# Will this change to a Trainium2 kernel pass its check?

The kernel runs 3 model parts in a row (siglip, confl, internlm) on the 8 cores of one Trainium2 chip. It is written with Tile and Bass and kept as a source tree under src/, which a build step joins into one file. The check builds it, runs it in the instruction-level simulator with the race detector on, and compares the outputs with a reference. The source before the change passes.

## The change

~~~diff
--- a/src/common/plan.py
+++ b/src/common/plan.py
@@ -42,7 +42,7 @@
                 ("iP", F, 128, 2, 128), ("iPb", BF, 128, 2, 128), ("idiag", BF, 128, 2, 128), ("iPT", BF, 128, 128, 2), ("mixI", BF, 128, 256))
 def weights():
     yield chain(86272, 94464, ("normS", BF, 128, 4, 288), ("normL", BF, 128, 8, 256))
-    yield chain(94880, 128480, ("sw_qkv", BF, 128, 3, 9, 144), ("sw_o", BF, 72, 2, 1152), ("sw_up", BF, 128, 9, 538), ("sw_down", BF, 128, 5, 1152))
+    yield chain(94880, 128480, ("sw_qkv", BF, 128, 3, 9, 144), ("sw_o", BF, 128, 2, 1152), ("sw_up", BF, 128, 9, 538), ("sw_down", BF, 128, 5, 1152))
     yield chain(94464, 102656, ("v0", BF, 128, 32, 128))
     yield chain(102656, 110848, ("iw_o", BF, 128, 2, 2048))
     yield chain(112096, 128480, ("v2", BF, 128, 32, 128), ("v3", BF, 128, 32, 128))
--- a/src/common/sems.py
+++ b/src/common/sems.py
@@ -1,4 +1,4 @@
-LOCAL = """up_pe up_act dn_pe dn_act dn_dve at_s at_m at_e at_p at_t
+LOCAL = """zero up_pe up_act dn_pe dn_act dn_dve at_s at_m at_e at_p at_t
 at_c at_v at_x con_pool con_dve col_act fin fin1 fin2 res_in
 vec_in2 vec_in3 n1_dve n1_pe n1_evd n1_act qk_pe qk_dve qk_act v_pe
 v_act v_dve res_pe res_act vec_in cst_dve vec_pe vec_dve rot_pe rot_dve
--- a/src/confl/attn.py
+++ b/src/confl/attn.py
@@ -5,8 +5,8 @@
     nc.tensor.wait_ge(s.rot_dve, 8)
     nc.tensor.wait_ge(s.rot_act, 4)
     rows = lambda hd: slice(64 * hd, 64 * hd + 64)
-    q = lambda hd, t: a["qT"][rows(hd), 0, t * 128 : t * 128 + 128]
-    k = lambda hd: a["kT"][rows(hd), 0, :]
+    q = lambda hd, t: a["qT"][:, hd, t * 128 : t * 128 + 128]
+    k = lambda hd: a["kT"][:, 0, :]
     v = lambda c, hd: a["V"][:, c, hd * DH : hd * DH + DH]
     mix = lambda hd, h: a["mixT"][rows(hd), 0, h * 256 : h * 256 + 256]
     out = lambda h: project(nc, a, s, stream, h, outs, tuple(x + h * y for x, y in zip(pieces, (4, 2, 2))))
--- a/src/confl/qkv.py
+++ b/src/confl/qkv.py
@@ -34,6 +34,10 @@
     for u in range(2):
         x = t.transpose(a.b16(VT, 256)[:, u * 128 : u * 128 + 128], a["vraw"][:, h, u * 128 : u * 128 + 128], a["ident"][:, :])
     x.then_inc(s.rot_pe, 1)
+def clear(nc, a, s):
+    nc.vector.wait_ge(s.at_s, 8)
+    nc.vector.memset(a["qT"][64:128, 0, :], 0.0)
+    nc.vector.memset(a["qT"][0:64, 1, :], 0.0)
 def rotate(nc, a, s, h):
     v, cols = nc.vector, slice(h * 256, h * 256 + 256)
     for i, (raw, dst) in enumerate(((a["qraw"], a["qT"]), (a["kraw"], a["kT"]))):
@@ -42,7 +46,11 @@
         v.tensor_tensor(t1, a.f32(SWAP[i], 256), a["sinT"][:, cols], ALU.mult)
         v.tensor_tensor(raw[:, cols], raw[:, cols], a["cosT"][:, cols], ALU.mult)
         v.drain()
-        v.tensor_tensor(dst[:, 0, cols], raw[:, cols], t1, ALU.add).then_inc(s.rot_dve, 1)
+        if i:
+            v.tensor_tensor(dst[:, 0, cols], raw[:, cols], t1, ALU.add).then_inc(s.rot_dve, 1)
+        else:
+            v.tensor_tensor(dst[0:64, 0, cols], raw[0:64, cols], t1[0:64, :], ALU.add)
+            v.tensor_tensor(dst[64:128, 1, cols], raw[64:128, cols], t1[64:128, :], ALU.add).then_inc(s.rot_dve, 1)
     nc.scalar.wait_ge(s.rot_pe, 6 * h + 6)
     nc.scalar.copy(a["V"][:, 2 * h : 2 * h + 2, 0:128], a.b16(VT, 256).rearrange("p (u e) -> p u e", u=2)).then_inc(s.rot_act, 1)
 
--- a/src/prologue.py
+++ b/src/prologue.py
@@ -1,7 +1,7 @@
 from src.common import consts, vectors
 from src.confl import plan as cplan
 from src.internlm import plan as iplan
-from src.siglip import entry
+from src.siglip import entry, qkv
 from src.siglip import plan as splan
 def first(nc, a, s, stream, ins, vs, vc, vt):
     splan.vectors(vs, ins)
@@ -9,7 +9,7 @@
     splan.load(nc, a, stream, ins)
     consts.make(nc, a, s)
     nc.sync.wait_ge(*stream.at(splan.WV))
-    splan.load_rest(nc, a, stream, ins)
+    splan.load_rest(nc, a, s, stream, ins)
     pid = nc.sync.partition_id()
     cplan.load(nc, a, stream, ins, pid)
     cplan.vectors(vc, vt, ins, pid)
@@ -22,6 +22,7 @@
     nc.scalar.wait_ge(s.vec_pe, 1)
     nc.scalar.copy(a["biasA"][:, :], ps[:, 0:9])
     nc.scalar.copy(a["gainA"][:, :], ps[:, 9:18]).then_inc(s.col_act, 1)
+    qkv.clear(nc, a, s)
     entry.residual_load(nc, a, s, ins, nc.gpsimd.partition_id())
     nc.tensor.wait_ge(s.col_act, 1)
     vectors.columns(nc, a, vs, a["rowS"], ps, loaded, s.vec_pe, slice(18, None))
--- a/src/schedule.py
+++ b/src/schedule.py
@@ -48,6 +48,7 @@
     sff.up(nc, a, s, stream, 0, up_bias, {0: lambda: schain.settle(nc, a, s, 1), 1: lambda: own.launch(nc, a, s, 1, 0, 288)})
     prologue.columns(nc, a, s, vt, vc)
     tables.expand(nc, a, s, stream, a["taps"])
+    cqkv.clear(nc, a, s)
     sff.down(nc, a, s, stream, 0, {})
     sff.up(nc, a, s, stream, 1, up_bias, {2: lambda: take(0), 4: lambda: go(0, 1, 0)})
     sff.down(nc, a, s, stream, 1, {1: lambda: out(0, 1)})
--- a/src/siglip/attn.py
+++ b/src/siglip/attn.py
@@ -2,8 +2,8 @@
 from src.siglip import plan
 from src.siglip.config import D, DH
 def run(nc, a, s, stream):
-    q = lambda hd, t: a["qT"][0:DH, hd, t * 128 : t * 128 + 128]
-    k = lambda hd: a["kT"][0:DH, hd, :]
+    q = lambda hd, t: a["qT"][:, hd, t * 128 : t * 128 + 128]
+    k = lambda hd: a["kT"][:, hd, :]
     v = lambda c, hd: a["V"][:, c, hd * DH : hd * DH + DH]
     mix = lambda hd, h: a["mixT"][0:DH, hd, h * 256 : h * 256 + 256]
     bias = lambda hd: a["qkvb"][0:DH, 4 + hd : 5 + hd]
@@ -24,7 +24,7 @@
     for h in range(2):
         own.prepare(nc, a, h, a["normS"][:, 0, :])
 def project(nc, a, s, stream, h):
-    lhs = lambda m, u: a["mixT"][0:DH, m, h * 256 + u * 128 : h * 256 + u * 128 + 128]
+    lhs = lambda m, u: a["mixT"][:, m, h * 256 + u * 128 : h * 256 + u * 128 + 128]
     ready = [(s.at_x, 2 * h + 1), (s.at_x, 2 * h + 2)]
-    mlp.down(nc, a, s, h, (6 * h, 3 * h, 3 * h), D, lhs, [DH, DH], a["sw_o"], ready, stream.at(plan.WO), True, {})
+    mlp.down(nc, a, s, h, (6 * h, 3 * h, 3 * h), D, lhs, [128, 128], a["sw_o"], ready, stream.at(plan.WO), True, {})
 
--- a/src/siglip/plan.py
+++ b/src/siglip/plan.py
@@ -17,10 +17,11 @@
         stream.load(nc.sync, X0 + t, a["xnat"][:, t, :], x[:, t, :])
     for i, n in enumerate(("w_q", "w_k", "w_v")):
         stream.load(nc.sync, WQ + i, a["sw_qkv"][:, i, :, :], rows(g(n), 9))
-def load_rest(nc, a, stream, ins):
+def load_rest(nc, a, s, stream, ins):
     g = lambda n: ins[f"siglip_{n}"]
     put = lambda i, out, in_: stream.load(nc.sync, i, out, in_)
-    put(WO, a["sw_o"][:, :, :], g("w_o").rearrange("(h p) n -> p h n", p=DH))
+    nc.sync.wait_ge(s.zero, 1)
+    put(WO, a["sw_o"][0:DH, :, :], g("w_o").rearrange("(h p) n -> p h n", p=DH))
     put(UP, a["sw_up"][:, :, :], rows(g("w_up"), 9))
     put(DOWN, a["sw_down"][:, 0:4, :], rows(g("w_down")[0:512, :], 4))
     put(DOWN_T, a["sw_down"][0:26, 4, :], g("w_down")[512:538, :])
--- a/src/siglip/qkv.py
+++ b/src/siglip/qkv.py
@@ -4,6 +4,11 @@
 ALU = mybir.AluOpType
 ACT = mybir.ActivationFunctionType
 BANKS = (4, 7, 5, 6)
+def clear(nc, a, s):
+    nc.gpsimd.wait_ge(s.vec_pe, 2)
+    for n in ("sw_o", "qT", "kT", "mixT"):
+        x = nc.gpsimd.memset(a[n][64:128, :, :], 0.0)
+    x.then_inc(s.zero, 1)
 def fold(nc, a, s, stream):
     t, w, ps, bias = nc.tensor, a["sw_qkv"], a.f32(0, 6), a["biasA"]
     t.wait_ge(s.col_act, 1)
@@ -41,6 +46,8 @@
         x.then_inc(s.qk_pe, 1)
 def keep(nc, a, s):
     nc.vector.wait_ge(s.fold_dve, 1)
+    for eng in (nc.vector, nc.scalar, nc.tensor):
+        eng.wait_ge(s.zero, 1)
     for g in range(4):
         i, hd = g // 2, g % 2
         ps, b = a.f32(BANKS[g])[0:DH, :], a["qkvb"][0:DH, g : g + 1]
~~~

## Review

The change adds a clear on gpsimd that zeroes the upper halves of sw_o, qT, kT and mixT, and a second clear on the vector engine for confl. This read of the plan is to find out where those tensors lie and which tensors share their bytes.

~~~text
$ cat -n src/common/plan.py | sed -n '1,80p'
1	from concourse import mybir
2	BF, F = mybir.dt.bfloat16, mybir.dt.float32
3	SLAB = 208896
4	def chain(o, end, *items):
5	    out = {}
6	    for name, dtype, *shape in items:
7	        n = 4 if dtype == F else 2
8	        for s in shape[1:]:
9	            n *= s
10	        out[name] = (o, shape, dtype)
11	        o += -(-n // 32) * 32
12	    assert o <= end, (items[0][0], o, end)
13	    return out
14	def constants():
15	    yield chain(0, 2176, ("ident", BF, 128, 128), ("sel", BF, 128, 2, 32), ("gsum", F, 128, 128), ("selg", BF, 4, 128),
16	                ("perm", BF, 128, 128), ("fold", F, 128, 32), ("ident32", F, 128, 128), ("junk", F, 128, 8))
17	    yield chain(2176, 11072, ("biasA", BF, 128, 9), ("gainA", F, 128, 9), ("colC", BF, 128, 96), ("vecS", F, 128, 64),
18	                ("vecC", F, 128, 96), ("taps", F, 128, 15), ("brow", BF, 4, 8, 288), ("qkvb", F, 128, 6), ("biasL", BF, 128, 4, 256))
19	def owner():
20	    both = lambda name, dtype, n: ((name + "0", dtype, 128, n), (name + "1", dtype, 128, n))
21	    yield chain(11072, 22528, ("xown", F, 128, 2, 288), *both("xn", BF, 288), *both("tmp", F, 288), ("normO", BF, 128, 2, 256),
22	                *both("hsend", BF, 288), ("st", F, 128, 2, 6), ("mv", F, 128, 2, 2), ("tot", F, 128, 2, 4), ("nw", F, 128, 2, 2, 4),
23	                *both("y0_", BF, 288), *both("y1_", BF, 256), ("y2", BF, 128, 256))
24	def exchange():
25	    both = lambda name, *shape: ((name + "0", BF, *shape), (name + "1", BF, *shape))
26	    yield chain(22528, 55296, *both("hall", 128, 8, 288), *both("part", 128, 2, 1152), *both("recv", 128, 2, 1152), *both("hid", 128, 5, 256))
27	    yield chain(22528, 50176, ("h1", BF, 128, 9, 512), ("xnat", BF, 128, 4, 1152), ("xn1_0", BF, 128, 1152), ("xn1_1", BF, 128, 1152),
28	                ("st1", F, 128, 4, 3, 6), ("mv1", F, 128, 4, 2), ("nx1", F, 128, 2, 2), ("nw1", F, 128, 2, 2, 2), ("x64", BF, 64, 1152))
29	    yield chain(50176, 55296, ("y2all", BF, 128, 8, 256))
30	def scratch():
31	    yield chain(55296, 67776, ("qT", BF, 128, 2, 512), ("kT", BF, 128, 2, 512), ("V", BF, 128, 4, 144), ("P", BF, 128, 3, 512),
32	                ("PT", BF, 128, 2, 512), ("mixT", BF, 128, 2, 512), ("sm", F, 128, 4, 4))
33	    yield chain(55296, 67776, ("rowS", BF, 1, 5632))
34	    yield chain(67776, 86272, ("cs", BF, 128, 2, 4, 32), ("cexp", BF, 128, 8, 128), ("cosT", BF, 128, 512), ("sinT", BF, 128, 512),
35	                ("swap", BF, 128, 128), ("diag", BF, 128, 15, 128), ("uT", BF, 128, 526), ("qraw", BF, 128, 512), ("kraw", BF, 128, 512),
36	                ("vraw", BF, 128, 2, 256), ("rt", F, 128, 2, 256), ("sig", F, 128, 2, 256), ("cst", F, 128, 4, 6), ("cmv", F, 128, 4, 2),
37	                ("csq", F, 128, 2, 4), ("ctot", F, 128, 2, 4), ("cstall", F, 128, 8, 8), ("cn", BF, 128, 4, 128))
38	    yield chain(68288, 70336, ("inverse", BF, 128, 3, 128))
39	    yield chain(77536, 86272, ("rowL", BF, 4, 10, 256))
40	    yield chain(67776, 86272, ("hI", BF, 128, 8, 128), ("it1", F, 128, 384), ("it2", F, 128, 384), ("rot", F, 128, 384), ("vN", BF, 128, 128),
41	                ("snew", F, 128, 2), ("qb", BF, 128, 256), ("qI", BF, 128, 128, 2), ("sT", F, 128, 256), ("im", F, 128, 4), ("isum", F, 128, 8),
42	                ("iP", F, 128, 2, 128), ("iPb", BF, 128, 2, 128), ("idiag", BF, 128, 2, 128), ("iPT", BF, 128, 128, 2), ("mixI", BF, 128, 256))
43	def weights():
44	    yield chain(86272, 94464, ("normS", BF, 128, 4, 288), ("normL", BF, 128, 8, 256))
45	    yield chain(94880, 128480, ("sw_qkv", BF, 128, 3, 9, 144), ("sw_o", BF, 72, 2, 1152), ("sw_up", BF, 128, 9, 538), ("sw_down", BF, 128, 5, 1152))
46	    yield chain(94464, 102656, ("v0", BF, 128, 32, 128))
47	    yield chain(102656, 110848, ("iw_o", BF, 128, 2, 2048))
48	    yield chain(112096, 128480, ("v2", BF, 128, 32, 128), ("v3", BF, 128, 32, 128))
49	    yield chain(128480, 175584, ("cw_f1up", BF, 128, 8, 512), ("cw_f1down", BF, 128, 4, 1024), ("cw_qkv", BF, 128, 3, 8, 128), ("cw_o", BF, 128, 1, 1024),
50	                ("cw_pw1", BF, 128, 2, 8, 128), ("cw_pw2", BF, 128, 1, 1024), ("cw_f2up", BF, 128, 8, 512), ("cw_f2down", BF, 128, 4, 1024))
51	    yield chain(128480, 144864, ("iw_qkv", BF, 128, 16, 512))
52	    yield chain(144864, 153056, ("v1", BF, 128, 32, 128))
53	    yield chain(175584, SLAB, ("kTc", BF, 128, 128, 128), ("ics", BF, 128, 2, 64))
54	    yield chain(191968, 208352, ("rowT", BF, 1, 1920), ("sg_qkv", BF, 128, 3, 9, 144))
55	def tables():
56	    for part in (constants, owner, exchange, scratch, weights):
57	        yield from part()
~~~

The plan lines answer the placement question: qT, kT, V, P, PT, mixT and sm form the chain at 55296, and rowS (one partition, 5632 elements) starts at the same byte; sw_o lies in the chain at 94880. This read is to find out the order of the kernel around the confl clear.

~~~text
$ cat -n src/schedule.py | sed -n '1,80p'
1	from concourse import mybir
2	from src import prologue
3	from src.common import outputs, own, plan, vectors
4	from src.common.arena import Arena
5	from src.common.sems import Sems
6	from src.common.stream import Stream
7	from src.common.warm import table, warm
8	from src.confl import attn, chain, conv, ff, tables
9	from src.confl import plan as cplan
10	from src.confl import qkv as cqkv
11	from src.internlm import keys, mix, scores, spread
12	from src.internlm import plan as iplan
13	from src.internlm import qkv as iqkv
14	from src.siglip import attn as sattn
15	from src.siglip import chain as schain
16	from src.siglip import ff as sff
17	from src.siglip import start
18	ACT = mybir.ActivationFunctionType
19	BF = mybir.dt.bfloat16
20	TAIL = """junk hI it1 it2 rot vN snew qb qI sT im isum iP iPb idiag iPT hall1 ident ident32 ics iw_qkv kTc xown
21	recv0 sel st mv tot nw tmp0 normO gsum y1_0 y1_1"""
22	LAST = "vN idiag iPT v0 v1 v2 v3 mixI iw_o part0 recv0 perm y1_1 sel y2 y2all"
23	LATER = "y2 y2all mixI y1_0 hI it1 it2 rot vN snew qb qI sT im isum iP iPb idiag iPT".split()
24	def blocks(nc, a, s, stream, vs, vc, vt, full):
25	    S, C = (lambda n: a["vecS"][:, vs.col[n] :]), (lambda n: a["vecC"][:, vc.col[n] :])
26	    C1 = lambda n: C(n)[:, 0:1]
27	    key = lambda c: keys.chunk(nc, a, s, stream, c, (4, 7))
28	    got = lambda h, k, factor: chain.collect(nc, a, s, h, k, factor)
29	    take = lambda h: chain.handover(nc, a, s, h, 1, 288)
30	    go = lambda h, k, n: chain.settle(nc, a, s, h, k, n)
31	    out = lambda h, k: own.launch(nc, a, s, h, k, 256)
32	    def finish():
33	        vectors.keep(nc, a.f32(7, vs.w), a["vecS"][:, 0 : vs.w], (s.vec_pe, 2), s.vec_dve)
34	        for eng in (nc.scalar, nc.vector, nc.tensor):
35	            eng.wait_ge(s.vec_dve, 1)
36	    start.run(nc, a, s, stream, S("b_q"), finish)
37	    sattn.run(nc, a, s, stream)
38	    table(nc, a, ACT.Gelu_apprx_tanh, 0)
39	    schain.collect(nc, a, s, 0)
40	    schain.settle(nc, a, s, 0)
41	    own.launch(nc, a, s, 0, 0, 288)
42	    nc.tensor.wait_ge(s.at_x, 4)
43	    tables.norms(nc, a, s, stream)
44	    nc.vector.wait_ge(s.tab_act, 11)
45	    nc.tensor.wait_ge(s.tab_act, 11)
46	    schain.collect(nc, a, s, 1)
47	    up_bias = a["vecS"][:, vs.col["b_up"] : vs.col["b_up"] + 4], S("b_up_t")
48	    sff.up(nc, a, s, stream, 0, up_bias, {0: lambda: schain.settle(nc, a, s, 1), 1: lambda: own.launch(nc, a, s, 1, 0, 288)})
49	    prologue.columns(nc, a, s, vt, vc)
50	    tables.expand(nc, a, s, stream, a["taps"])
51	    sff.down(nc, a, s, stream, 0, {})
52	    sff.up(nc, a, s, stream, 1, up_bias, {2: lambda: take(0), 4: lambda: go(0, 1, 0)})
53	    sff.down(nc, a, s, stream, 1, {1: lambda: out(0, 1)})
54	    table(nc, a, ACT.Silu, 1)
55	    tables.turn(nc, a, s)
56	    up1 = lambda h, hooks: ff.up(nc, a, s, stream, h, "f1", 10 + 4 * h, 2, C("b_f1up"), cplan.F1UP, hooks)
57	    down1 = lambda h, hooks: ff.down(nc, a, s, stream, h, "f1", 10 + 4 * h, (24 + 4 * h, 18 + 4 * h, 6), cplan.F1DOWN, hooks)
58	    up1(0, {2: lambda: take(1), 3: lambda: go(1, 1, 0)})
59	    down1(0, {0: lambda: out(1, 1)})
60	    nc.tensor.wait_ge(s.tab_dve, 3)
61	    key(0)
62	    up1(1, {1: lambda: got(0, 2, 0.5), 2: lambda: go(0, 2, 1), 3: lambda: own.launch(nc, a, s, 0, 2, 256, False)})
63	    down1(1, {})
64	    cqkv.project(nc, a, s, stream, 0, 3, (26, 6), C1, {1: lambda: got(1, 2, 0.5), 2: lambda: go(1, 2, 1)})
65	    out(1, 2)
66	    cqkv.rotate(nc, a, s, 0)
67	    cqkv.project(nc, a, s, stream, 1, 3, (26, 6), C1)
68	    table(nc, a, ACT.Exp, 2)
69	    cqkv.rotate(nc, a, s, 1)
70	    for h in range(2):
71	        outputs.send(nc, s, full[0], a[f"y0_{h}"][:, :], h, s.yout0)
72	    attn.run(nc, a, s, stream, 8, 4, (32, 26, 6))
73	    table(nc, a, ACT.Sigmoid, 3)
74	    for h in range(2):
75	        got(h, 3, 1.0)
76	        go(h, 3, 2)
77	        out(h, 3)
78	    key(1)
79	    nc.tensor.wait_ge(s.dn_act, 30)
80	    nc.tensor.wait_ge(s.dn_dve, 10)
~~~

This read is to find out what stands before the siglip clear on the gpsimd, sync and tensor queues in the prologue, and where vec_pe reaches 2.

~~~text
$ cat -n src/prologue.py | sed -n '1,60p'
1	from src.common import consts, vectors
2	from src.confl import plan as cplan
3	from src.internlm import plan as iplan
4	from src.siglip import entry
5	from src.siglip import plan as splan
6	def first(nc, a, s, stream, ins, vs, vc, vt):
7	    splan.vectors(vs, ins)
8	    vectors.load(nc.scalar, vs, a["rowS"], s.vec_in)
9	    splan.load(nc, a, stream, ins)
10	    consts.make(nc, a, s)
11	    nc.sync.wait_ge(*stream.at(splan.WV))
12	    splan.load_rest(nc, a, stream, ins)
13	    pid = nc.sync.partition_id()
14	    cplan.load(nc, a, stream, ins, pid)
15	    cplan.vectors(vc, vt, ins, pid)
16	    iplan.vectors(vc, ins)
17	    vectors.load(nc.sync, vt, a["rowT"], s.vec_in3)
18	    vectors.load_columns(nc.sync, vc, a["colC"], s.vec_in2)
19	    nc.tensor.wait_ge(s.con_dve, 1)
20	    ps, loaded = a.f32(7, vs.w), (s.vec_in, 16 * len(vs.loads))
21	    vectors.columns(nc, a, vs, a["rowS"], ps, loaded, s.vec_pe, slice(0, 18))
22	    nc.scalar.wait_ge(s.vec_pe, 1)
23	    nc.scalar.copy(a["biasA"][:, :], ps[:, 0:9])
24	    nc.scalar.copy(a["gainA"][:, :], ps[:, 9:18]).then_inc(s.col_act, 1)
25	    entry.residual_load(nc, a, s, ins, nc.gpsimd.partition_id())
26	    nc.tensor.wait_ge(s.col_act, 1)
27	    vectors.columns(nc, a, vs, a["rowS"], ps, loaded, s.vec_pe, slice(18, None))
28	def later(nc, a, s, stream, ins):
29	    nc.sync.wait_ge(s.v_pe, 4)
30	    iplan.values(nc, a, stream, ins, 0)
31	    nc.sync.wait_ge(s.vec_pe, 3)
32	    for r in range(4):
33	        nc.sync.wait_ge(s.gat[r % 2], 16 * (r // 2 + 1))
34	        nc.sync.wait_ge(s.up_pe, (1, 6, 11, 15)[r])
35	        iplan.keys(nc, a, stream, ins, range(2 * r, 2 * r + 2))
36	    nc.sync.wait_ge(s.gat[1], 48)
37	    iplan.weights(nc, a, stream, ins)
38	    iplan.last(nc, a, stream, ins)
39	    iplan.values(nc, a, stream, ins, 2)
40	    iplan.values(nc, a, stream, ins, 3)
41	    nc.sync.wait_ge(s.dn_pe, 40)
42	    nc.sync.wait_ge(s.conv, 16)
43	    iplan.values(nc, a, stream, ins, 1)
44	def columns(nc, a, s, vt, vc):
45	    vectors.columns(nc, a, vt, a["rowT"], a.f32(4, 15), (s.vec_in3, 16), s.vec_pe)
46	    vectors.keep(nc, a.f32(4, 15), a["taps"][:, :], (s.vec_pe, 3), s.vec_dve)
47	    vectors.keep(nc, a["colC"][:, 0 : vc.w], a["vecC"][:, 0 : vc.w], (s.vec_in2, 16 * len(vc.loads)), s.vec_dve)
48	    for eng in (nc.scalar, nc.vector):
49	        eng.wait_ge(s.vec_dve, 3)
~~~

This read is to find out which engines write qT and kT in siglip, and which waits they carry before the first write.

~~~text
$ cat -n src/siglip/qkv.py | sed -n '1,80p'
1	from concourse import mybir
2	from src.siglip import plan
3	from src.siglip.config import DH, HEADS, K, QKV, SCALE
4	ALU = mybir.AluOpType
5	ACT = mybir.ActivationFunctionType
6	BANKS = (4, 7, 5, 6)
7	def fold(nc, a, s, stream):
8	    t, w, ps, bias = nc.tensor, a["sw_qkv"], a.f32(0, 6), a["biasA"]
9	    t.wait_ge(s.col_act, 1)
10	    for i in range(3):
11	        t.wait_ge(*stream.at(plan.WQ + i))
12	        for hd in range(HEADS):
13	            out = ps[0:DH, 2 * i + hd : 2 * i + hd + 1]
14	            for c in range(K):
15	                x = t.matmul(out, w[:, i, c, hd * DH : hd * DH + DH], bias[:, c : c + 1], start=c == 0, stop=c == K - 1, skip_group_check=True)
16	    x.then_inc(s.fold_pe, 1)
17	def scale(nc, a, s, stream, i):
18	    nc.vector.wait_ge(s.col_act, 1)
19	    nc.vector.wait_ge(*stream.at(plan.WQ + i))
20	    gain = a["gainA"][:, :].unsqueeze(2).broadcast_to([128, K, QKV])
21	    nc.vector.tensor_tensor(a["sg_qkv"][:, i, :, :], a["sw_qkv"][:, i, :, :], gain, ALU.mult).then_inc(s.fold_w, 1)
22	def scale_k(nc, a, s, stream):
23	    nc.scalar.wait_ge(s.col_act, 1)
24	    nc.scalar.wait_ge(*stream.at(plan.WK))
25	    for c in range(K):
26	        x = nc.scalar.activation(a["sg_qkv"][:, 1, c, :], a["sw_qkv"][:, 1, c, :], ACT.Copy, scale=a["gainA"][:, c : c + 1])
27	    x.then_inc(s.fold_k, 1)
28	def biases(nc, a, s, rows):
29	    nc.vector.wait_ge(s.fold_pe, 1)
30	    nc.vector.tensor_tensor(a["qkvb"][0:DH, :], a.f32(0, 6)[0:DH, :], rows[0:DH, 0:6], ALU.add).then_inc(s.fold_dve, 1)
31	def keys(nc, a, s, h):
32	    t, h1, w = nc.tensor, a["h1"], a["sg_qkv"]
33	    t.wait_ge(s.n1_act, 2 * h + 2)
34	    t.wait_ge(s.n1_evd, 2 * h + 2)
35	    for g in range(4):
36	        i, hd = g // 2, g % 2
37	        t.wait_ge(*((s.fold_w, 1), (s.fold_k, 1))[i])
38	        ps = a.f32(BANKS[g])[0:DH, h * 256 : h * 256 + 256]
39	        for c in range(K):
40	            x = t.matmul(ps, w[:, i, c, hd * DH : hd * DH + DH], h1[:, c, h * 256 : h * 256 + 256], start=c == 0, stop=c == K - 1, skip_group_check=True)
41	        x.then_inc(s.qk_pe, 1)
42	def keep(nc, a, s):
43	    nc.vector.wait_ge(s.fold_dve, 1)
44	    for g in range(4):
45	        i, hd = g // 2, g % 2
46	        ps, b = a.f32(BANKS[g])[0:DH, :], a["qkvb"][0:DH, g : g + 1]
47	        if i:
48	            nc.scalar.wait_ge(s.fold_dve, 1)
49	            nc.scalar.wait_ge(s.qk_pe, 5 + g)
50	            nc.scalar.activation(a["kT"][0:DH, hd, :], ps, ACT.Identity, bias=b).then_inc(s.qk_act, 1)
51	        else:
52	            nc.vector.wait_ge(s.qk_pe, 5 + g)
53	            nc.vector.tensor_scalar(a["qT"][0:DH, hd, :], ps, b, SCALE, ALU.add, ALU.mult).then_inc(s.qk_dve, 1)
54	def values(nc, a, s):
55	    t, h1, w = nc.tensor, a["h1"], a["sg_qkv"]
56	    t.wait_ge(s.fold_w, 2)
57	    t.wait_ge(s.fold_dve, 1)
58	    for u in range(4):
59	        ps = a.f32(u, QKV)
60	        for c in range(K):
61	            x = t.matmul(ps, h1[:, c, u * 128 : u * 128 + 128], w[:, 2, c, :], start=c == 0, stop=c == K - 1)
62	        x.then_inc(s.v_pe, 1)
63	        eng, sem = ((nc.scalar, s.v_act), (nc.vector, s.v_dve))[u % 2]
64	        eng.wait_ge(s.v_pe, u + 1)
65	        (eng.tensor_copy if u % 2 else eng.copy)(a["V"][:, u, 0:QKV], ps).then_inc(sem, 1)
~~~

This read is to find out how the confl attention uses qT, kT and mixT before the change, and which counts it waits for.

~~~text
$ cat -n src/confl/attn.py | sed -n '1,60p'
1	from src.common import attention, mlp
2	from src.confl import plan
3	from src.confl.config import D, DH
4	def run(nc, a, s, stream, n, outs, pieces):
5	    nc.tensor.wait_ge(s.rot_dve, 8)
6	    nc.tensor.wait_ge(s.rot_act, 4)
7	    rows = lambda hd: slice(64 * hd, 64 * hd + 64)
8	    q = lambda hd, t: a["qT"][rows(hd), 0, t * 128 : t * 128 + 128]
9	    k = lambda hd: a["kT"][rows(hd), 0, :]
10	    v = lambda c, hd: a["V"][:, c, hd * DH : hd * DH + DH]
11	    mix = lambda hd, h: a["mixT"][rows(hd), 0, h * 256 : h * 256 + 256]
12	    out = lambda h: project(nc, a, s, stream, h, outs, tuple(x + h * y for x, y in zip(pieces, (4, 2, 2))))
13	    attention.run(nc, a, s, n, q, k, v, mix, lambda hd: 0.0, DH, 64, 5, lambda: out(0))
14	    out(1)
15	def project(nc, a, s, stream, h, outs, pieces):
16	    lhs = lambda m, u: a["mixT"][:, 0, h * 256 + u * 128 : h * 256 + u * 128 + 128]
17	    mlp.down(nc, a, s, h, pieces, D, lhs, [128], a["cw_o"], [(s.at_x, outs + 2 * h + 2)], stream.at(plan.WO), True, {})
~~~

This read is to find out which engine writes qT in the confl rotation and which waits stand before it.

~~~text
$ cat -n src/confl/qkv.py | sed -n '1,70p'
1	from concourse import mybir
2	from src.common import tokens
3	from src.common.exchange import ARRIVE
4	from src.confl import plan
5	from src.confl.config import K, SCALE
6	ALU = mybir.AluOpType
7	ACT = mybir.ActivationFunctionType
8	ACC, SWAP, VT = (0, 1, 4), (7, 2), 3
9	def project(nc, a, s, stream, h, arrived, copies, vec, hooks={}):
10	    t, v, hall, w = nc.tensor, nc.vector, a[f"hall{h}"], a["cw_qkv"]
11	    cols = slice(h * 256, h * 256 + 256)
12	    t.wait_ge(s.gat[h], ARRIVE * arrived)
13	    for i in range(3):
14	        t.wait_ge(*stream.at(plan.WQ + i))
15	        if h:
16	            t.wait_ge(*((s.rot_dve, 1), (s.rot_dve, 2), (s.rot_act, 1))[i])
17	        for c in range(K):
18	            x = t.matmul(a.f32(ACC[i], 256), w[:, i, c, :], tokens.half(hall, c), start=c == 0, stop=c == K - 1)
19	        x.then_inc(s.rot_pe, 1)
20	        hooks.get(i, lambda: None)()
21	        if i < 2:
22	            v.wait_ge(s.rot_pe, 6 * h + i + 1)
23	            raw = a["qraw"] if i == 0 else a["kraw"]
24	            v.tensor_scalar(raw[:, cols], a.f32(ACC[i], 256), vec("b_k" if i else "b_q"), 1.0 if i else SCALE, ALU.add, ALU.mult).then_inc(s.rot_dve, 1)
25	        else:
26	            nc.scalar.wait_ge(s.rot_pe, 6 * h + 3)
27	            nc.scalar.activation(a["vraw"][:, h, :], a.f32(ACC[2], 256), ACT.Identity, bias=vec("b_v")).then_inc(s.rot_act, 1)
28	    t.wait_ge(s.dn_act, copies[0])
29	    t.wait_ge(s.dn_dve, copies[1])
30	    for i, raw in enumerate((a["qraw"], a["kraw"])):
31	        t.wait_ge(s.rot_dve, 4 * h + i + 1)
32	        t.matmul(a.f32(SWAP[i], 256), a["swap"][:, :], raw[:, cols], start=True, stop=True).then_inc(s.rot_pe, 1)
33	    t.wait_ge(s.rot_act, 2 * h + 1)
34	    for u in range(2):
35	        x = t.transpose(a.b16(VT, 256)[:, u * 128 : u * 128 + 128], a["vraw"][:, h, u * 128 : u * 128 + 128], a["ident"][:, :])
36	    x.then_inc(s.rot_pe, 1)
37	def rotate(nc, a, s, h):
38	    v, cols = nc.vector, slice(h * 256, h * 256 + 256)
39	    for i, (raw, dst) in enumerate(((a["qraw"], a["qT"]), (a["kraw"], a["kT"]))):
40	        t1 = a["rt"][:, i, :]
41	        v.wait_ge(s.rot_pe, 6 * h + 4 + i)
42	        v.tensor_tensor(t1, a.f32(SWAP[i], 256), a["sinT"][:, cols], ALU.mult)
43	        v.tensor_tensor(raw[:, cols], raw[:, cols], a["cosT"][:, cols], ALU.mult)
44	        v.drain()
45	        v.tensor_tensor(dst[:, 0, cols], raw[:, cols], t1, ALU.add).then_inc(s.rot_dve, 1)
46	    nc.scalar.wait_ge(s.rot_pe, 6 * h + 6)
47	    nc.scalar.copy(a["V"][:, 2 * h : 2 * h + 2, 0:128], a.b16(VT, 256).rearrange("p (u e) -> p u e", u=2)).then_inc(s.rot_act, 1)
~~~

src/confl/attn.py line 5 waits for rot_dve 8. This read is to find out which engines read and write qT, kT and mixT in the attention loop, and in what order.

~~~text
$ cat -n src/common/attention.py | sed -n '1,70p'
1	from concourse import mybir
2	from src.common.warm import warm
3	ALU = mybir.AluOpType
4	ACT = mybir.ActivationFunctionType
5	AX = mybir.AxisListType
6	COMBOS = 8
7	PV = ((2, 3), (4, 7))
8	def score(nc, a, s, n, i, q, k):
9	    if n + i > 1:
10	        nc.tensor.wait_ge(s.at_e, n + i - 1)
11	    nc.tensor.matmul(a.f32(i % 2), q(i % 2, i // 2), k(i % 2), start=True, stop=True).then_inc(s.at_s, 1)
12	def peak(nc, a, s, n, i):
13	    nc.vector.wait_ge(s.at_s, n + i + 1)
14	    nc.vector.tensor_reduce(a["sm"][:, i % 4, 0:1], a.f32(i % 2), AX.X, ALU.max, negate=True).then_inc(s.at_m, 1)
15	def power(nc, a, s, n, i):
16	    sm = a["sm"][:, i % 4, :]
17	    nc.scalar.wait_ge(s.at_m, n + i + 1)
18	    if n + i > 2:
19	        nc.scalar.wait_ge(s.at_t, n + i - 2)
20	    nc.scalar.activation(a["P"][:, i % 3, :], a.f32(i % 2), ACT.Exp, bias=sm[:, 0:1], accum_out=sm[:, 1:2]).then_inc(s.at_e, 1)
21	def scale(nc, a, s, n, i):
22	    v, sm = nc.vector, a["sm"][:, i % 4, :]
23	    v.wait_ge(s.at_e, n + i + 1)
24	    v.reciprocal(sm[:, 2:3], sm[:, 1:2])
25	    v.drain()
26	    if n + i > 2:
27	        v.wait_ge(s.at_t, n + i - 2)
28	    v.tensor_scalar(a["inverse"][:, i % 3, :], a["ident"][:, :], sm[:, 2:3], None, ALU.mult).then_inc(s.at_p, 1)
29	def turn(nc, a, s, n, i):
30	    t, P, ps = nc.tensor, a["P"][:, i % 3, :], a.f32(5 + i % 2)
31	    t.wait_ge(s.at_p, n + i + 1)
32	    if n + i > 1:
33	        t.wait_ge(s.at_c, n + i - 1)
34	    for c in range(4):
35	        x = t.matmul(ps[:, c * 128 : c * 128 + 128], P[:, c * 128 : c * 128 + 128], a["inverse"][:, i % 3, :], start=True, stop=True, skip_group_check=True)
36	    x.then_inc(s.at_t, 1)
37	def keep(nc, a, s, n, i):
38	    nc.scalar.wait_ge(s.at_t, n + i + 1)
39	    if n + i > 1:
40	        nc.scalar.wait_ge(s.at_v, n + i - 1)
41	    nc.scalar.copy(a["PT"][:, i % 2, :], a.f32(5 + i % 2)).then_inc(s.at_c, 1)
42	def region(a, i, dh, rows):
43	    lo = rows * (i % 2)
44	    return a.bank[PV[i // 4][i % 2]][lo : lo + dh, 0:256]
45	def weigh(nc, a, s, n, i, v, dh, rows):
46	    nc.tensor.wait_ge(s.at_c, n + i + 1)
47	    c0 = (i // 2 % 2) * 128
48	    po = region(a, i, dh, rows)[:, c0 : c0 + 128]
49	    for c in range(4):
50	        x = nc.tensor.matmul(po, v(c, i % 2), a["PT"][:, i % 2, c * 128 : c * 128 + 128], start=c == 0, stop=c == 3, skip_group_check=True)
51	    x.then_inc(s.at_v, 1)
52	def out(nc, a, s, n, i, mix, bias, dh, rows):
53	    nc.vector.wait_ge(s.at_v, n + i + 1)
54	    nc.vector.tensor_scalar(mix(i % 2, i // 4), region(a, i, dh, rows), bias(i % 2), None, ALU.add).then_inc(s.at_x, 1)
55	def run(nc, a, s, n, q, k, v, mix, bias, dh, rows, idle, ahead):
56	    score(nc, a, s, n, 0, q, k)
57	    peak(nc, a, s, n, 0)
58	    power(nc, a, s, n, 0)
59	    score(nc, a, s, n, 1, q, k)
60	    peak(nc, a, s, n, 1)
61	    warm(nc, a, idle, PV[0][0])
62	    for i in range(COMBOS + 1):
63	        if i < COMBOS:
64	            if i + 1 < COMBOS:
65	                power(nc, a, s, n, i + 1)
66	            scale(nc, a, s, n, i)
67	            if i + 2 < COMBOS:
68	                score(nc, a, s, n, i + 2, q, k)
69	                peak(nc, a, s, n, i + 2)
70	            turn(nc, a, s, n, i)
~~~

src/common/attention.py answers the reader question: the tensor queue reads qT and kT in score, and the vector queue writes mixT in out. The order in src/schedule.py calls start.run before sattn.run. This read is to find out where keep stands in it.

~~~text
$ cat -n src/siglip/start.py | sed -n '1,60p'
1	from src.siglip import entry, plan, qkv
2	def run(nc, a, s, stream, rows, finish):
3	    for pair in range(2):
4	        for j in range(2):
5	            entry.statistics(nc, a, 2 * pair + j, stream.at(plan.X0 + 2 * pair + j))
6	        entry.normalize(nc, a, s, pair)
7	        if pair == 0:
8	            qkv.scale(nc, a, s, stream, 0)
9	        for j in range(2):
10	            entry.turn(nc, a, s, 2 * pair + j)
11	            entry.keep(nc, a, s, 2 * pair + j)
12	        if pair == 0:
13	            qkv.scale_k(nc, a, s, stream)
14	            finish()
15	        else:
16	            qkv.scale(nc, a, s, stream, 2)
17	        qkv.keys(nc, a, s, pair)
18	    qkv.fold(nc, a, s, stream)
19	    qkv.biases(nc, a, s, rows)
20	    qkv.keep(nc, a, s)
21	    qkv.values(nc, a, s)
22	    entry.residual(nc, a, s)
~~~

src/siglip/start.py puts keep after keys, fold and biases, and before values. The prologue calls vectors.columns twice before the siglip block. This read is to find out how vec_pe is incremented there and which waits and loads stand before those increments.

~~~text
$ cat -n src/common/vectors.py | sed -n '1,75p'
1	class Vectors:
2	    def __init__(self):
3	        self.n, self.w, self.col, self.loads, self.cuts = 0, 0, {}, [], []
4	    def add(self, name, ap, k=1, blocks=1):
5	        n = ap.shape[0]
6	        self.col[name] = self.w
7	        self.loads.append((self.n, n, ap))
8	        for b in range(blocks):
9	            m = n // blocks
10	            for c in range(k):
11	                self.cuts.append((self.w, self.n + b * m + c, m // k, k))
12	                self.w += 1
13	        self.n += n
14	class Columns:
15	    def __init__(self):
16	        self.w, self.col, self.loads = 0, {}, []
17	    def add(self, name, ap, k=1):
18	        self.col[name] = self.w
19	        self.loads.append((self.w, k, ap))
20	        self.w += k
21	def load_columns(eng, vec, tile, sem):
22	    for lo, k, ap in vec.loads:
23	        eng.dma_start(out=tile[:, lo : lo + k], in_=ap.rearrange("(p k) -> p k", k=k)).then_inc(sem, 16)
24	def load(eng, vec, row, sem):
25	    for lo, n, ap in vec.loads:
26	        eng.dma_start(out=row[:, lo : lo + n], in_=ap.rearrange("(r n) -> r n", r=1)).then_inc(sem, 16)
27	def columns(nc, a, vec, row, ps, loaded, sem, part=slice(None)):
28	    t, one = nc.tensor, a["ident"][0:1, 0:1]
29	    if not part.start:
30	        t.matmul(ps, a["ident"][:, :], a["sel"][:, 0, 16:17].broadcast_to([128, vec.w]), start=True, stop=True, skip_group_check=True)
31	    t.wait_ge(*loaded)
32	    for w, lo, n, k in vec.cuts[part]:
33	        x = t.matmul(ps[0:n, w : w + 1], row[:, lo : lo + (n - 1) * k + 1 : k], one, start=True, stop=True, skip_group_check=True)
34	    x.then_inc(sem, 1)
35	def keep(nc, ps, out, ready, sem):
36	    nc.vector.wait_ge(*ready)
37	    nc.vector.tensor_copy(out, ps).then_inc(sem, 1)
38	def spread(nc, a, banks, rows, out, loaded, pe, act):
39	    t, n, W = nc.tensor, rows.shape[1], rows.shape[2]
40	    per = 512 // W
41	    for load in loaded:
42	        t.wait_ge(*load)
43	    for j in range(0, n, per):
44	        ps, k = a.f32(banks[j // per]), min(per, n - j)
45	        if j // per > 1 or (j and banks[0] == banks[1]):
46	            t.wait_ge(act[0], act[1] + j // per - (banks[0] != banks[1]))
47	        for i in range(k):
48	            x = t.matmul(ps[:, i * W : i * W + W], a["selg"][:, :], rows[:, j + i, :], start=True, stop=True, skip_group_check=True)
49	        x.then_inc(pe[0], 1)
50	        nc.scalar.wait_ge(pe[0], pe[1] + j // per + 1)
51	        nc.scalar.copy(out[:, j : j + k, :], ps[:, 0 : k * W].rearrange("p (i w) -> p i w", i=k)).then_inc(act[0], 1)
~~~

In the diff, src/siglip/attn.py reads sw_o and src/siglip/plan.py is where the change loads it. This search is to find out every line of src that names sw_o, qT, kT, mixT, rowS or vec_pe.

~~~text
$ grep -rnE 'sw_o|"qT"|"kT"|mixT|rowS|vec_pe|load_rest|iw_o' src
src/prologue.py:8:    vectors.load(nc.scalar, vs, a["rowS"], s.vec_in)
src/prologue.py:12:    splan.load_rest(nc, a, stream, ins)
src/prologue.py:21:    vectors.columns(nc, a, vs, a["rowS"], ps, loaded, s.vec_pe, slice(0, 18))
src/prologue.py:22:    nc.scalar.wait_ge(s.vec_pe, 1)
src/prologue.py:27:    vectors.columns(nc, a, vs, a["rowS"], ps, loaded, s.vec_pe, slice(18, None))
src/prologue.py:31:    nc.sync.wait_ge(s.vec_pe, 3)
src/prologue.py:45:    vectors.columns(nc, a, vt, a["rowT"], a.f32(4, 15), (s.vec_in3, 16), s.vec_pe)
src/prologue.py:46:    vectors.keep(nc, a.f32(4, 15), a["taps"][:, :], (s.vec_pe, 3), s.vec_dve)
src/schedule.py:22:LAST = "vN idiag iPT v0 v1 v2 v3 mixI iw_o part0 recv0 perm y1_1 sel y2 y2all"
src/schedule.py:33:        vectors.keep(nc, a.f32(7, vs.w), a["vecS"][:, 0 : vs.w], (s.vec_pe, 2), s.vec_dve)
src/internlm/mix.py:24:            x = t.matmul(a.f32(bank), a["mixI"][:, g * 128 : g * 128 + 128], a["iw_o"][:, g, n * 512 : n * 512 + 512], start=g == 0, stop=g == 1)
src/internlm/plan.py:26:    stream.load(nc.sync, WO, a["iw_o"][:, :, :], ins["internlm_w_o"].rearrange("(g p) n -> p g n", p=128))
src/common/plan.py:31:    yield chain(55296, 67776, ("qT", BF, 128, 2, 512), ("kT", BF, 128, 2, 512), ("V", BF, 128, 4, 144), ("P", BF, 128, 3, 512),
src/common/plan.py:32:                ("PT", BF, 128, 2, 512), ("mixT", BF, 128, 2, 512), ("sm", F, 128, 4, 4))
src/common/plan.py:33:    yield chain(55296, 67776, ("rowS", BF, 1, 5632))
src/common/plan.py:45:    yield chain(94880, 128480, ("sw_qkv", BF, 128, 3, 9, 144), ("sw_o", BF, 72, 2, 1152), ("sw_up", BF, 128, 9, 538), ("sw_down", BF, 128, 5, 1152))
src/common/plan.py:47:    yield chain(102656, 110848, ("iw_o", BF, 128, 2, 2048))
src/common/sems.py:4:v_act v_dve res_pe res_act vec_in cst_dve vec_pe vec_dve rot_pe rot_dve
src/confl/attn.py:8:    q = lambda hd, t: a["qT"][rows(hd), 0, t * 128 : t * 128 + 128]
src/confl/attn.py:9:    k = lambda hd: a["kT"][rows(hd), 0, :]
src/confl/attn.py:11:    mix = lambda hd, h: a["mixT"][rows(hd), 0, h * 256 : h * 256 + 256]
src/confl/attn.py:16:    lhs = lambda m, u: a["mixT"][:, 0, h * 256 + u * 128 : h * 256 + u * 128 + 128]
src/confl/conv.py:62:            nc.scalar.activation(a["mixT"][:, 0, h * 256 : h * 256 + 256], a.b16(5 + h, 256), ACT.Silu, bias=vec("b_dw"), scale=vec("g_dw")).then_inc(s.cv_act, 1)
src/confl/conv.py:64:    lhs = lambda m, u: a["mixT"][:, 0, h * 256 + u * 128 : h * 256 + u * 128 + 128]
src/confl/qkv.py:39:    for i, (raw, dst) in enumerate(((a["qraw"], a["qT"]), (a["kraw"], a["kT"]))):
src/siglip/attn.py:5:    q = lambda hd, t: a["qT"][0:DH, hd, t * 128 : t * 128 + 128]
src/siglip/attn.py:6:    k = lambda hd: a["kT"][0:DH, hd, :]
src/siglip/attn.py:8:    mix = lambda hd, h: a["mixT"][0:DH, hd, h * 256 : h * 256 + 256]
src/siglip/attn.py:27:    lhs = lambda m, u: a["mixT"][0:DH, m, h * 256 + u * 128 : h * 256 + u * 128 + 128]
src/siglip/attn.py:29:    mlp.down(nc, a, s, h, (6 * h, 3 * h, 3 * h), D, lhs, [DH, DH], a["sw_o"], ready, stream.at(plan.WO), True, {})
src/siglip/plan.py:20:def load_rest(nc, a, stream, ins):
src/siglip/plan.py:23:    put(WO, a["sw_o"][:, :, :], g("w_o").rearrange("(h p) n -> p h n", p=DH))
src/siglip/qkv.py:50:            nc.scalar.activation(a["kT"][0:DH, hd, :], ps, ACT.Identity, bias=b).then_inc(s.qk_act, 1)
src/siglip/qkv.py:53:            nc.vector.tensor_scalar(a["qT"][0:DH, hd, :], ps, b, SCALE, ALU.add, ALU.mult).then_inc(s.qk_dve, 1)
~~~

The siglip clear has one increment for four gpsimd memsets. This search is to find out where the docs say what an increment on a later instruction guarantees.

~~~text
$ grep -rnE 'drain|in order|same engine|race detector' docs
(library or docs, not printed)
~~~

The docs search pointed to docs/trainium-docs/engines/04-gpsimd-engine.md line 122, on when a gpsimd write counts as landed, and line 145, on the race detector. This read is to find out whether the increment behind four memsets covers the first three.

~~~text
$ cat -n docs/trainium-docs/engines/04-gpsimd-engine.md | sed -n '105,160p'
(library or docs, not printed)
~~~

The docs lines did not show how the detector treats the first three gpsimd memsets once the fourth increments zero; docs/trainium-docs/engines/04-gpsimd-engine.md lines 118 to 145 say each of the eight Q7 cores inside gpsimd runs its own shares in order and an instruction's completion needs all eight of them. The hazard stays weighed as open but unlikely. Does the changed kernel pass the check?

## Verdict

1. The change pads siglip contractions from 72 to 128 rows and confl scores from 64 to 128, with zeros from two clears.
2. Siglip clear: src/siglip/qkv.py keep now makes vector, scalar and tensor wait for zero before qT, kT and mixT are written; sync waits for zero before the WO load, so rows 64 to 71 are overwritten after the memset.
3. Cycle: zero needs vec_pe 2, which needs scalar-queue loads, con_dve and col_act (src/prologue.py 8, 19 to 27); sync waits only behind WV, and residual_load follows the clear. No cycle.
4. vec_pe 3 comes from tensor after its zero wait, so no semaphore race.
5. Memory: rowS is one partition (src/common/plan.py 33), clear starts at 64. sw_o starts at 94880+7776=102656, where v0 ends; iw_o shares those bytes, but its load follows later sync waits for gat and up_pe (src/prologue.py 31 to 38), likely after the sw_o reads.
6. Confl clear: at_s 8 ends the siglip qT reads (src/common/attention.py 11); at_s 9 needs rot_dve 8 from vector behind the clear. rot_dve still counts 8; each slot of qT is data in its own half and zero elsewhere, so products agree.
7. Weightiest: one increment for four gpsimd memsets; per-core order likely covers them, detector treatment unread, open. Passes.

Forecast: passes.

## The check

~~~text
tile_stack_siglip_confl_internlm.py: 41 modules, 1414 lines
Relative error of output 0 in the simulator: 3.649e-03
Relative error of output 1 in the simulator: 4.975e-03
Relative error of output 2 in the simulator: 6.442e-03
1 passed
~~~

## What the pass rests on

The check answered the question: the changed kernel passes, with largest relative error 6.442e-03 on output 2. The wait of the sync queue for zero in src/siglip/plan.py load_rest is chosen, since the memset covers rows 64 to 127 of sw_o and the WO load rows 0 to 71. Does the detector report the pair once that wait is gone?

The wait of the sync queue for zero orders the gpsimd memset of sw_o rows 64 to 127 before the WO load of rows 0 to 71. Both write rows 64 to 71. Without it, the sync queue passes from the WV wait straight to the load, and the waits for zero on the vector, scalar and tensor queues in keep order neither write against the other. The run should end with a data race between the gpsimd memset and the load on sw_o.

~~~diff
--- a/src/siglip/plan.py
+++ b/src/siglip/plan.py
@@ -20,7 +20,6 @@
 def load_rest(nc, a, s, stream, ins):
     g = lambda n: ins[f"siglip_{n}"]
     put = lambda i, out, in_: stream.load(nc.sync, i, out, in_)
-    nc.sync.wait_ge(s.zero, 1)
     put(WO, a["sw_o"][0:DH, :, :], g("w_o").rearrange("(h p) n -> p h n", p=DH))
     put(UP, a["sw_up"][:, :, :], rows(g("w_up"), 9))
     put(DOWN, a["sw_down"][:, 0:4, :], rows(g("w_down")[0:512, :], 4))
~~~

The simulator should stop with RaceCondition: the gpsimd memset of sw_o in src/siglip/qkv.py clear against the WO dma_start in src/common/stream.py, on rows 64 to 71.

~~~text
tile_stack_siglip_confl_internlm.py: 41 modules, 1413 lines
E   concourse.bass_interp.WorkerRaceCondition: Worker process crashed during simulation: 1 (exit code 1), 2 (exit code 1), 3 (exit code 1), 4 (exit code 1), 5 (exit code 1), 6 (exit code 1), 7 (exit code 1), 8 (exit code 1)
E   Worker 1 raised bass_rust.RaceCondition: Single-core race (core 0)
E   WRITE(timed_kernel/sw_o_193) without proper synchronization with prior op WRITE(timed_kernel/sw_o_193) that updates load7 to 16, but this WRITE only waited on load7 >= 0. The prior op is SDMA packets on HWDGE queue of SP (qSPDynamicHW) engines 0,1,2,3,4,5,6,7,8,9,10,11 (#7 on engine 0).
E   Prior Instruction I-248 :  SP DMACopy wait:S[load6]>=16 out=[dt.bfloat16@timed_kernel/sw_o_193_set:[[2304, 72], [1152, 2], [1, 1152]]] in=[dt.bfloat16@siglip_w_o_set:[[1152, 72], [82944, 2], [1, 1152]]] queue=qSPDynamicHW mode=Copy oob_is_err=True cce_op=AluOpType.bypass single_packet=False ant_dge_precooked=True  update:S[load7]+=16 layer=timed_kernel
E   Current Instruction I-348 :  PL Memset wait:S[vec_pe]>=2 out=[dt.bfloat16@timed_kernel/sw_o_193_set+147456:[[2304, 64], [1, 2304]]] mode=Const constant=0  layer=timed_kernel
E   Prior WRITE AP: PhysicalAccessPattern(ap=[[2304, 72], [1152, 2], [1, 1152]], offset=0, dtype=dt.bfloat16, dynamic_ap_info=None, memref='timed_kernel/sw_o_193', memsetref='timed_kernel/sw_o_193_set', shape_register=None, bass_ap=None)
E   Current WRITE AP: PhysicalAccessPattern(ap=[[2304, 64], [1, 2304]], offset=147456, dtype=dt.bfloat16, dynamic_ap_info=None, memref='timed_kernel/sw_o_193', memsetref='timed_kernel/sw_o_193_set', shape_register=None, bass_ap=None)
E   Shadow view of prior WRITE:101
E   Shadow view of current WRITE:110
E   Prior Instruction Traceback:
E     File "test_sim_stack_siglip_confl_internlm.py", line 1161, in test_tile_stack_siglip_confl_internlm
E       _rtest()
E     File "test_sim_stack_siglip_confl_internlm.py", line 867, in test_tile_stack_siglip_confl_internlm
E       _ret = tile_stack_siglip_confl_internlm_kernel(tc, ins, outs)
E     File "src/main.py:6, in tile_stack_siglip_confl_internlm_kernel
E       schedule__run(tc, ins, outs)
E     File "src/schedule.py:144, in schedule__run
E       prologue__first(nc, a, s, stream, ins, vs, vc, vt)
E     File "src/prologue.py:12, in prologue__first
E       siglip_plan__load_rest(nc, a, s, stream, ins)
E     File "src/siglip/plan.py:23, in siglip_plan__load_rest
E       put(siglip_plan__WO, a["sw_o"][0:siglip_config__DH, :, :], g("w_o").rearrange("(h p) n -> p h n", p=siglip_config__DH))
E     File "src/siglip/plan.py:22, in <lambda>
E       put = lambda i, out, in_: stream.load(nc.sync, i, out, in_)
E     File "src/common/stream.py:10, in load
E       eng.dma_start(out=out, in_=in_).then_inc(self.ring[i % common_stream__RING], 16)
E   Current Instruction Traceback:
E     File "test_sim_stack_siglip_confl_internlm.py", line 1161, in test_tile_stack_siglip_confl_internlm
E       _rtest()
E     File "test_sim_stack_siglip_confl_internlm.py", line 867, in test_tile_stack_siglip_confl_internlm
E       _ret = tile_stack_siglip_confl_internlm_kernel(tc, ins, outs)
E     File "src/main.py:6, in tile_stack_siglip_confl_internlm_kernel
E       schedule__run(tc, ins, outs)
E     File "src/schedule.py:144, in schedule__run
E       prologue__first(nc, a, s, stream, ins, vs, vc, vt)
E     File "src/prologue.py:25, in prologue__first
E       siglip_qkv__clear(nc, a, s)
E     File "src/siglip/qkv.py:10, in siglip_qkv__clear
E       x = nc.gpsimd.memset(a[n][64:128, :, :], 0.0)
E   caused by RuntimeError: in instruction I-348: OpDebugInfo(OpDebugInfoData { op_name: None, tensorizer_id: None, filename: Some("tile_stack_siglip_confl_internlm.py"), lineno: Some(331), bass_funcname: Some("siglip_qkv__clear"), kernel_name: Some("test_tile_stack_siglip_confl_internlm:timed_kernel"), 
E   (The other workers' errors are in this exception's `raised`, and on stderr.)
1 failed
~~~

## Why

In src/siglip/qkv.py, clear zeroes rows 64 to 127 of sw_o on gpsimd, and its last memset increments zero. In src/siglip/plan.py, load_rest has the sync queue wait for zero before the WO load fills rows 0 to 71, so on the shared rows 64 to 71 the weights land after the zeros. The changed kernel passed; with that wait alone removed, the run ended in RaceCondition, naming the WO load as prior and the memset of sw_o as current. The runs do not isolate the waits for zero in keep, the vec_pe wait, or the confl clear with its at_s wait. For sw_o, one load alone held before the change, a memset and an overlapping load ordered by zero held after it, and the same two writes without that wait failed.

Read before the verdict: src/common/plan.py:1-80, src/schedule.py:1-80, src/prologue.py:1-60, src/siglip/qkv.py:1-80, src/confl/attn.py:1-60, src/confl/qkv.py:1-70, src/common/attention.py:1-70, src/siglip/start.py:1-60, src/common/vectors.py:1-75, docs/trainium-docs/engines/04-gpsimd-engine.md:105-160.
